# Will this change to a Trainium2 kernel pass its check?

The kernel runs 3 model parts in a row (gemma270, modernb, openelm) on the 8 cores of one Trainium2 chip. It is written with Tile and Bass and kept as a source tree under src/, which a build step joins into one file. The check builds it, runs it in the instruction-level simulator with the race detector on, and compares the outputs with a reference. The source before the change passes.

## The change

~~~diff
--- a/src/common/consts.py
+++ b/src/common/consts.py
@@ -53,7 +53,7 @@
     return pieces
 def gain_columns(core, rows, first, last):
     n = last - first
-    ps = core.arena.bank(7, [n], BF16)
+    ps = core.arena.bank(6, [n], BF16)
     core.nc.tensor.transpose(ps[:, 0:n], rows[0:n], core.tile("ident")[0:n, 0:n])
     core.nc.vector.tensor_copy(core.tile("gains")[:, first:last], ps[:, 0:n])
 def affine(core, out, src, scale, shift):
--- a/src/common/core.py
+++ b/src/common/core.py
@@ -1,4 +1,5 @@
 from src.common.acttable import ActTable
+from src.common.warm import Warm
 class Core:
     def __init__(self, tc, ins, outs, arena, scratch):
         self.tc, self.nc, self.ins, self.outs, self.arena, self.scratch = tc, tc.nc, ins, outs, arena, scratch
@@ -7,6 +8,7 @@
         self.gathered = {}
         self.columns = {}
         self.act = ActTable(self)
+        self.warm = Warm(self)
     def tile(self, name):
         return self.arena.tile(name)
     def tmp(self, tag, shape, dtype, bufs=2):
--- a/src/common/norms.py
+++ b/src/common/norms.py
@@ -20,13 +20,14 @@
     sq = core.tmp(tag, [P, *shape], BF16)
     core.nc.scalar.activation(sq[:], src, ACT.Square)
     return sq
-def rms(core, sums, x, shape, n, eps):
-    column_sums(core, sums, squares(core, x, shape), shape[0])
+def rms(core, sums, x, shape, n, eps, gap=0):
+    last = column_sums(core, sums, squares(core, x, shape), shape[0])
+    core.warm.fill(last, gap)
     return rstd(core, sums, n, eps)
 def rms_scale(core, out, x, gains, sums, n, eps):
     shape = x.shape[1:]
     z = core.tmp("work_a", [P, *shape], F32)
     core.nc.vector.tensor_tensor(z[:], x[:], gains, ALU.mult)
-    r = rms(core, sums, x[:], shape, n, eps)
+    r = rms(core, sums, x[:], shape, n, eps, 800)
     core.nc.vector.tensor_tensor(out[:], z[:], r[:].unsqueeze(1).to_broadcast([P, *shape]), ALU.mult)
 
--- /dev/null
+++ b/src/common/warm.py
@@ -0,0 +1,18 @@
+from src.common.hw import BANK_F32
+from src.common.order import after
+BANK = 7
+COLUMN_NS = 0.5
+class Warm:
+    def __init__(self, core):
+        self.core = core
+        self.out = None
+    def fill(self, last, ns):
+        core = self.core
+        zeros = core.tile("zeros")
+        if self.out is None:
+            self.out = core.arena.bank(BANK, [BANK_F32])
+            core.nc.vector.memset(zeros[:], 0.0)
+        for _ in range(round(ns / COLUMN_NS / BANK_F32)):
+            mm = core.nc.tensor.matmul(self.out[:, 0:BANK_F32], core.tile("ident")[:], zeros[:], start=True, stop=True)
+            after(core, mm, last)
+
--- a/src/gemma270/config.py
+++ b/src/gemma270/config.py
@@ -15,12 +15,12 @@
         self.key_tiles = size // 16
         self.hidden_step = hidden_step
         self.score_banks, self.turn_banks, self.mix_bank = banks["scores"], banks["turn"], banks["mix"]
-        self.out_bank, self.sum_bank = banks["out"], banks["sums"]
-A = Group("A", 0, 64, 4, scores=(4, 5), turn=(0, 7), mix=6, out=3, sums=3)
-B = Group("B", 64, 96, 2, scores=(4, 5, 6, 7), turn=(0, 1), mix=2, out=2, sums=1)
+        self.out_bank, self.sum_bank, self.query_banks = banks["out"], banks["sums"], banks["queries"]
+A = Group("A", 0, 64, 4, scores=(4, 5), turn=(0, 1), mix=6, out=3, sums=3, queries=(6,))
+B = Group("B", 64, 96, 2, scores=(4, 5, 6), turn=(0, 1), mix=2, out=2, sums=1, queries=(6, 2))
 GROUPS = (A, B)
 HIDDEN_BANKS = (0, 1)
-KEY_BANK, VALUE_BANK, QUERY_BANKS = 4, 5, (6, 7)
+KEY_BANK, VALUE_BANK = 4, 5
 G_A, G_QN, G_KN, G_A2, G_M, G_M2 = 0, 10, 14, 18, 28, 38
 def gain_row(ins, name, first, count):
     return ins[f"gemma270_{name}"].rearrange("l (k p) -> (l k) p", p=128), first, count, 1
--- a/src/gemma270/ffn.py
+++ b/src/gemma270/ffn.py
@@ -8,7 +8,7 @@
         self.acc, self.sums = output_bank(core, g)
         self.last = self.product = None
     def add(self):
-        add_normed(self.core, self.g, self.acc, self.sums, G_M2 + 5 * self.i, self.core.tile(f"g{self.i}.eps2{self.g.tag}"))
+        add_normed(self.core, self.g, self.acc, self.sums, self.last, G_M2 + 5 * self.i, self.core.tile(f"g{self.i}.eps2{self.g.tag}"))
     def down(self, f):
         core, s, n = self.core, f"g{self.i}.", self.g.size
         hid, w = core.tile(s + "hid" + self.g.tag), core.stream[f"{s}w_down{f // 4}"]
--- a/src/gemma270/plan.py
+++ b/src/gemma270/plan.py
@@ -2,7 +2,7 @@
 from src.common.hw import BF16, F32, I32
 from src.common.stream import rows_of
 from src.gemma270.config import A, DIM_TILES, GROUPS, HIDDEN_TILES, LAYERS, TOKENS
-STAGES = ["g0.preA", "g0.preB", "g0.attA", "g0.attB", "g0.outA", "g0.outB", "g0.ffnA", "g0.postA", "g1.preA", "g0.ffnB"]
+STAGES = ["g0.preA", "g0.preB", "g0.attA", "g0.outA", "g0.attB", "g0.ffnA", "g0.outB", "g0.postA", "g1.preA", "g0.ffnB"]
 STAGES += ["g1.attA", "g1.preB", "g1.outA", "g1.ffnA", "g1.attB", "g1.postA", "g1.outB", "g1.ffnB", "g1.postB"]
 def buffers():
     n = TOKENS
--- a/src/gemma270/project.py
+++ b/src/gemma270/project.py
@@ -8,11 +8,13 @@
     bank = core.arena.bank(g.out_bank, [DIM_TILES * n])
     own = g.sum_bank == g.out_bank
     return view(bank, DIM_TILES, n), bank[:, DIM_TILES * n : (DIM_TILES + 1) * n] if own else None
-def add_normed(core, g, ps, sums, first_gain, plus=None):
+def add_normed(core, g, ps, sums, last, first_gain, plus=None):
     n, x, v = g.size, core.tile("g.x" + g.tag), core.nc.vector
     shape = [P, DIM_TILES, n]
     sums = core.arena.bank(g.sum_bank, [n])[:, 0:n] if sums is None else sums
-    norms.column_sums(core, sums, norms.squares(core, ps, [DIM_TILES, n]), DIM_TILES)
+    core.warm.fill(last, 500)
+    done = norms.column_sums(core, sums, norms.squares(core, ps, [DIM_TILES, n]), DIM_TILES)
+    core.warm.fill(done, 1500)
     z = core.tmp("work_a", shape, F32)
     v.tensor_tensor(z[:], ps, core.gain_block(first_gain, DIM_TILES, n), ALU.mult)
     r = norms.rstd(core, sums, DIM, EPS, plus=plus)
@@ -23,8 +25,8 @@
     m, w = core.tile(s + "mix" + g.tag), core.stream[s + "w_o"]
     ps, sums = output_bank(core, g)
     for o in range(DIM_TILES):
-        chain(core, ps[:, o, :], [(w[:, 2 * a + e, cols(o)], m[:, e, a, :]) for a in range(4) for e in range(2)])
-    add_normed(core, g, ps, sums, G_A2 + 5 * i)
+        last = chain(core, ps[:, o, :], [(w[:, 2 * a + e, cols(o)], m[:, e, a, :]) for a in range(4) for e in range(2)])
+    add_normed(core, g, ps, sums, last, G_A2 + 5 * i)
     x, h, r, plus = (core.tile(t + g.tag) for t in ("g.x", s + "h2", s + "r2", s + "eps2"))
     core.nc.vector.tensor_tensor(h[:], x[:], core.gain_block(G_M + 5 * i, DIM_TILES, n), ALU.mult)
     sums = core.arena.bank(g.sum_bank, [n])[:, 0:n]
--- a/src/gemma270/qkv.py
+++ b/src/gemma270/qkv.py
@@ -4,7 +4,7 @@
 from src.common.hw import ACT
 from src.common.matmul import chain, cols, project
 from src.common.order import as_written
-from src.gemma270.config import DIM, DIM_TILES, EPS, G_A, G_KN, G_QN, GROUPS, HEAD, KEY_BANK, QUERY_BANKS, VALUE_BANK
+from src.gemma270.config import DIM, DIM_TILES, EPS, G_A, G_KN, G_QN, GROUPS, HEAD, KEY_BANK, VALUE_BANK
 def tables(core, i, kinds="kq"):
     s = f"g{i}."
     cos, sin = core.tile("g.cos"), core.tile("g.sin")
@@ -39,7 +39,7 @@
     heads = 512 // (2 * n)
     c, sn = (core.tile(f"{s}q{x}")[:, :, g.cols] for x in "cs")
     for j, first in enumerate(range(0, 4, heads)):
-        ps = core.arena.bank(QUERY_BANKS[j], [heads * 2 * n])[:, 0 : heads * 2 * n].rearrange("p (h e n) -> p h e n", h=heads, e=2)
+        ps = core.arena.bank(g.query_banks[j], [heads * 2 * n])[:, 0 : heads * 2 * n].rearrange("p (h e n) -> p h e n", h=heads, e=2)
         for a in range(heads):
             for e in range(2):
                 done = project(core, ps[:, a, e, :], core.stream[s + "w_q"], cols(2 * (first + a) + e), h, DIM_TILES)
--- a/src/modernb/attend.py
+++ b/src/modernb/attend.py
@@ -5,20 +5,20 @@
 from src.modernb.config import KEY_TILES, PAIRS
 def scores(core, a):
     q, keys = core.tile("m.q"), core.tile("m.keys")
-    ps = core.arena.bank(a % 4, [512])
+    ps = core.arena.bank(a % 3, [512])
     pick = keys[:, :, a, :].rearrange("p r (j i) -> p j r i", i=16)
     core.nc.tensor.matmul(ps[:, 0:512], q[:, a].rearrange("p s n -> p (s n)"), pick, start=True, stop=False)
     core.nc.tensor.matmul(ps[:, 0:512], core.tile("ident")[:], core.tile("m.mask")[:], start=False, stop=True)
     return ps[:, 0:512]
 def mix(core, a, p):
     nc, vals, out = core.nc, core.tile("m.vals"), core.tile("m.mix")
-    ps = view(core.arena.bank(4 + a % 2, [512], BF16), KEY_TILES, P)
+    ps = view(core.arena.bank(3 + a % 2, [512], BF16), KEY_TILES, P)
     for j in range(KEY_TILES):
         nc.tensor.transpose(ps[:, j, :], p[:, cols(j)], core.tile("ident")[:])
     pt = core.tmp("turned", [P, KEY_TILES, P], BF16)
     copy = nc.vector.tensor_copy if a % 2 else nc.scalar.copy
     copy(pt[:], ps)
-    ps = core.arena.bank(6 + a % 2, [P])
+    ps = core.arena.bank(5 + a % 2, [P])
     chain(core, ps[:, 0:P], [(vals[:, j, cols(a)], pt[:, j, :]) for j in range(KEY_TILES)])
     for half, copy in enumerate((nc.vector.tensor_copy, nc.scalar.copy)):
         rows = slice(64 * half, 64 * half + 64)
--- a/src/modernb/output.py
+++ b/src/modernb/output.py
@@ -4,7 +4,7 @@
 from src.modernb.config import DIM_TILES, TOKENS
 def send(core):
     nc, y, rows = core.nc, core.tile("m.y"), core.tile("m.y_rows")
-    ps = view(core.arena.bank(7, [768], BF16), DIM_TILES, 128)
+    ps = view(core.arena.bank(6, [768], BF16), DIM_TILES, 128)
     for k in range(DIM_TILES):
         nc.tensor.transpose(ps[0:TOKENS, k, :], y[:, k, :], core.tile("ident")[:])
     nc.vector.tensor_copy(rows[:], ps[0:TOKENS].rearrange("p k f -> p (k f)"))
--- a/src/modernb/qkv.py
+++ b/src/modernb/qkv.py
@@ -33,7 +33,7 @@
     nc.gpsimd.memset(q[:], 0.0)
     with as_written(core, "PE"):
         take(core)
-        layer_norm(core, h, core.tile("m.x"), core.tile("m.x"), G_A, (6, 7))
+        layer_norm(core, h, core.tile("m.x"), core.tile("m.x"), G_A, (6, 5))
         a, b, _ = turned(core, 0, w["m.w_k"], h, 1.0)
         nc.vector.tensor_tensor(k[:], a[:], b[:], ALU.add)
         flat = lambda t: t.rearrange("p r k n -> p r (k n)")
--- a/src/openelm/attend.py
+++ b/src/openelm/attend.py
@@ -22,7 +22,7 @@
     pt, pt_new = core.tile("o.pt"), core.tile("o.pt_new")
     own = core.tmp("o_own", [P, SEQS], BF16)
     nc.vector.tensor_scalar(own[0:ROWS], core.tile("owner")[0:ROWS, 0:SEQS], p[:, PAST : PAST + 1], None, ALU.mult)
-    ts = view(core.arena.bank(7, [SLOTS * ROWS]), SLOTS, ROWS)
+    ts = view(core.arena.bank(0, [SLOTS * ROWS]), SLOTS, ROWS)
     for j in range(SLOTS):
         nc.tensor.matmul(ts[0:KEY_PARTS, j, :], p[:, j * KEY_PARTS : (j + 1) * KEY_PARTS], ident, start=True, stop=True)
     nc.vector.tensor_copy(pt[:], ts[0:KEY_PARTS])
--- a/src/openelm/cache.py
+++ b/src/openelm/cache.py
@@ -6,7 +6,7 @@
     return 64 * len(PAIRS[n])
 def key_columns(core, n):
     nc, past, keys = core.nc, core.stream["o.k_past"], core.tile("o.keys")
-    ps = view(core.arena.bank(4 + n % 4, [1024], BF16), SLOTS, KEY_PARTS)
+    ps = view(core.arena.bank(4 + n % 3, [1024], BF16), SLOTS, KEY_PARTS)
     for half, (c, k) in enumerate(PAIRS[n]):
         for j in range(SLOTS):
             out = ps[64 * half : 64 * half + 64, j, :]
--- a/src/openelm/ffn.py
+++ b/src/openelm/ffn.py
@@ -10,7 +10,7 @@
     ex = Exchange(core, [parts], 1)
     first = 0
     for f, m in enumerate(HIDDEN):
-        ps = view(core.arena.bank(4 + f, [2 * ALL_SEQS]), 2, ALL_SEQS)
+        ps = view(core.arena.bank((4, 5, 6, 0)[f], [2 * ALL_SEQS]), 2, ALL_SEQS)
         for j, name in enumerate(("o.w_gate", "o.w_up")):
             chain(core, ps[0:m, j, :], [(w[name][:, k, first : first + m], h[:, k]) for k in range(DIM_TILES)])
         g = core.tmp("act", [P, ALL_SEQS], BF16)
--- a/src/schedule.py
+++ b/src/schedule.py
@@ -18,6 +18,7 @@
         Buf("gains", [88], F32, "load", "end"),
         Buf("ident", [128], BF16, "load", "end"),
         Buf("ones", [128], BF16, "load", "end"),
+        Buf("zeros", [512], BF16, "load", "end"),
         Buf("head_ones", [128], BF16, "load", "end"),
         Buf("turn", [128], BF16, "late", "end"),
         Buf("owner", [4], BF16, "late", "end"),
@@ -80,10 +81,13 @@
     second_layer(core, first)
 def first_layer(core):
     g_attend.attend(core, 0, A)
-    g_attend.attend(core, 0, B)
     g_project.project_out(core, 0, A)
+    ffn = Ffn(core, 0, A).run(0, 8)
+    with behind(core, ffn.last):
+        g_attend.attend(core, 0, B)
+    ffn.run(8, 16)
     g_project.project_out(core, 0, B)
-    Ffn(core, 0, A).run(0, 16).add()
+    ffn.add()
     core.ex = g_qkv.exchange(core, 1)
     g_qkv.tables(core, 1)
     g_qkv.keys_values(core, 1, A, core.ex)
~~~

## Review

The change moves PSUM banks, adds filler matmuls in warm.py, and reorders attend and Ffn in schedule.py. Which lines of src/ place PSUM tiles through arena.bank, and with which bank numbers?

~~~text
$ grep -rnE '\.bank\(|_bank|BANK' src
src/modernb/norm.py:8:    sums = core.arena.bank(banks[0], [TOKENS])[:, 0:TOKENS]
src/modernb/norm.py:12:    sums = core.arena.bank(banks[1], [TOKENS])[:, 0:TOKENS]
src/modernb/output.py:7:    ps = view(core.arena.bank(7, [768], BF16), DIM_TILES, 128)
src/modernb/project.py:8:    ps = view(core.arena.bank(0, [384]), DIM_TILES, TOKENS)
src/modernb/ffn.py:9:        ps = view(core.arena.bank(3 + f % 4, [2 * TOKENS]), 2, TOKENS)
src/modernb/ffn.py:15:    ps = view(core.arena.bank(0, [384]), DIM_TILES, TOKENS)
src/modernb/attend.py:8:    ps = core.arena.bank(a % 4, [512])
src/modernb/attend.py:15:    ps = view(core.arena.bank(4 + a % 2, [512], BF16), KEY_TILES, P)
src/modernb/attend.py:21:    ps = core.arena.bank(6 + a % 2, [P])
src/modernb/load.py:11:    ps = view(core.arena.bank(3, [2 * TOKENS], BF16), 2, TOKENS)
src/modernb/qkv.py:16:    ps = view(core.arena.bank(bank, [384]), DIM_TILES, TOKENS)
src/modernb/qkv.py:24:    ps2 = view(core.arena.bank(bank + 1, [384]), DIM_TILES, TOKENS)
src/modernb/qkv.py:41:        ps = core.arena.bank(2, [1024])
src/common/arena.py:1:from src.common.hw import BANK_BYTES, BANK_F32, BF16, F32, P, width
src/common/arena.py:59:        banks = -(-size // BANK_BYTES)
src/common/arena.py:62:        whole = self.psum.tile([P, banks * BANK_F32 * 4 // width(dtype)], dtype, name=f"b{first}_{self.count}", tag=f"b{first}_{self.count}", offset=first * BANK_BYTES)
src/common/consts.py:56:    ps = core.arena.bank(7, [n], BF16)
src/common/hw.py:7:BANK_BYTES = 2048
src/common/hw.py:8:BANK_F32 = 512
src/gemma270/config.py:17:        self.score_banks, self.turn_banks, self.mix_bank = banks["scores"], banks["turn"], banks["mix"]
src/gemma270/config.py:18:        self.out_bank, self.sum_bank = banks["out"], banks["sums"]
src/gemma270/config.py:22:HIDDEN_BANKS = (0, 1)
src/gemma270/config.py:23:KEY_BANK, VALUE_BANK, QUERY_BANKS = 4, 5, (6, 7)
src/gemma270/output.py:12:        ps = view(core.arena.bank(banks[s], [640], BF16), DIM_TILES, 128)
src/gemma270/project.py:6:def output_bank(core, g):
src/gemma270/project.py:8:    bank = core.arena.bank(g.out_bank, [DIM_TILES * n])
src/gemma270/project.py:9:    own = g.sum_bank == g.out_bank
src/gemma270/project.py:14:    sums = core.arena.bank(g.sum_bank, [n])[:, 0:n] if sums is None else sums
src/gemma270/project.py:24:    ps, sums = output_bank(core, g)
src/gemma270/project.py:30:    sums = core.arena.bank(g.sum_bank, [n])[:, 0:n]
src/gemma270/ffn.py:3:from src.gemma270.config import DIM_TILES, G_M2, HIDDEN_BANKS, HIDDEN_TILES
src/gemma270/ffn.py:4:from src.gemma270.project import add_normed, output_bank
src/gemma270/ffn.py:8:        self.acc, self.sums = output_bank(core, g)
src/gemma270/ffn.py:22:            ps = core.arena.bank(HIDDEN_BANKS[t // step % 2], [step * 2 * n])[:, 0 : step * 2 * n].rearrange("p (f j n) -> p f j n", f=step, j=2)
src/gemma270/attend.py:7:BANK_KEYS = 512
src/gemma270/attend.py:15:    for first in range(0, n, BANK_KEYS):
src/gemma270/attend.py:16:        size = min(BANK_KEYS, n - first)
src/gemma270/attend.py:21:        ps = core.arena.bank(g.score_banks[core.scores % len(g.score_banks)], [size])
src/gemma270/attend.py:35:        ps = view(core.arena.bank(g.turn_banks[core.turns % 2], [512], BF16), 4, P)
src/gemma270/attend.py:41:    ps = view(core.arena.bank(g.mix_bank, [256]), 2, P)
(66 lines in all)
~~~

The list shows bank numbers, cut at 40 of 66 lines, with modernb, gemma270 and common visible; Ffn holds self.acc from output_bank while project_out also calls output_bank. How does the arena place and release PSUM and SBUF tiles?

~~~text
$ cat -n src/common/arena.py | sed -n '1,75p'
1	from src.common.hw import BANK_BYTES, BANK_F32, BF16, F32, P, width
2	SBUF_BYTES = 207 * 1024
3	SCRATCH_BYTES = 29 * 1024
4	class Buf:
5	    def __init__(self, name, shape, dtype, first, last, parts=P):
6	        self.name, self.shape, self.dtype, self.first, self.last, self.parts = name, list(shape), dtype, first, last, parts
7	        size = width(dtype)
8	        for n in shape:
9	            size *= n
10	        self.bytes = -(-size // 32) * 32
11	        self.offset = None
12	def lay_out(bufs, stages):
13	    order = {s: i for i, s in enumerate(stages)}
14	    top, done = 0, []
15	    for b in sorted(bufs, key=lambda b: -b.bytes):
16	        lo, hi = order[b.first], order[b.last]
17	        assert lo <= hi, b.name
18	        near = sorted((d for d in done if order[d.first] <= hi and order[d.last] >= lo), key=lambda d: d.offset)
19	        at = 0
20	        for d in near:
21	            if at + b.bytes <= d.offset:
22	                break
23	            at = max(at, d.offset + d.bytes)
24	        b.offset = at
25	        done.append(b)
26	        top = max(top, at + b.bytes)
27	    return top
28	class Arena:
29	    def __init__(self, tc, stack, bufs, stages):
30	        self.bufs = {b.name: b for b in bufs}
31	        assert len(self.bufs) == len(bufs)
32	        self.fixed = lay_out(bufs, stages)
33	        self.ring_bytes = (SBUF_BYTES - SCRATCH_BYTES - self.fixed) // 64 * 64
34	        print("bytes: fixed", self.fixed, "ring", self.ring_bytes)
35	        assert self.ring_bytes > 0
36	        self.sbuf = stack.enter_context(tc.sbuf_pool(name="arena", bufs=1))
37	        self.psum = stack.enter_context(tc.psum_pool(name="banks", bufs=1))
38	        self.at = 0
39	        self.count = 0
40	        self.tiles = {}
41	    def tile(self, name):
42	        if name not in self.tiles:
43	            b = self.bufs[name]
44	            self.tiles[name] = self.sbuf.tile([b.parts, *b.shape], b.dtype, name=f"a_{b.name}", tag=f"a_{b.name}", offset=b.offset)
45	        return self.tiles[name]
46	    def chunk(self, name, shape, dtype=BF16, parts=P):
47	        size = width(dtype)
48	        for n in shape:
49	            size *= n
50	        size = -(-size // 64) * 64
51	        if self.at + size > self.ring_bytes:
52	            self.at = 0
53	        at, self.at = self.at, self.at + size
54	        return self.sbuf.tile([parts, *shape], dtype, name=f"w_{name}", tag=f"w_{name}", offset=self.fixed + at)
55	    def bank(self, first, shape, dtype=F32, parts=P):
56	        size = width(dtype)
57	        for n in shape:
58	            size *= n
59	        banks = -(-size // BANK_BYTES)
60	        assert first + banks <= 8
61	        self.count += 1
62	        whole = self.psum.tile([P, banks * BANK_F32 * 4 // width(dtype)], dtype, name=f"b{first}_{self.count}", tag=f"b{first}_{self.count}", offset=first * BANK_BYTES)
63	        return whole
64	def view(tile, *dims, parts=P, start=0):
65	    n = 1
66	    for d in dims:
67	        n *= d
68	    flat = tile[0:parts, start : start + n]
69	    if len(dims) == 1:
70	        return flat
71	    names = "abcd"[: len(dims)]
72	    return flat.rearrange(f"p ({' '.join(names)}) -> p {' '.join(names)}", **dict(zip(names, dims)))
~~~

Arena.bank makes a fresh psum.tile per call at a fixed offset, and arena.tile makes each named SBUF tile once. The remaining bank users are unknown. Which lines in openelm place banks or hold bank 7?

~~~text
$ grep -rnE '\.bank\(|_bank\(|banks?\b.*=|BANKS?\b' src/openelm
src/openelm/output.py:9:    total = core.arena.bank(0, [288])
src/openelm/output.py:17:        ps = view(core.arena.bank(1 + half, [768], BF16), 6, 128)
src/openelm/project.py:15:    ps = view(core.arena.bank(1, [36]), DIM_TILES, SEQS)
src/openelm/project.py:23:    r = norms.rms(core, core.arena.bank(2, [SEQS])[:, 0:SEQS], x2, [DIM_TILES, SEQS], DIM, EPS)
src/openelm/ffn.py:13:        ps = view(core.arena.bank(4 + f, [2 * ALL_SEQS]), 2, ALL_SEQS)
src/openelm/ffn.py:20:    ps = view(core.arena.bank(3, [DIM_TILES * ALL_SEQS]), DIM_TILES, ALL_SEQS)
src/openelm/cache.py:9:    ps = view(core.arena.bank(4 + n % 4, [1024], BF16), SLOTS, KEY_PARTS)
src/openelm/attend.py:14:    ps = core.arena.bank(5, [1024])
src/openelm/attend.py:25:    ts = view(core.arena.bank(7, [SLOTS * ROWS]), SLOTS, ROWS)
src/openelm/attend.py:29:    new = core.arena.bank(4, [ROWS])
src/openelm/attend.py:35:    ps = view(core.arena.bank(3, [COUPLES * 8]), COUPLES, 8)
src/openelm/qkv.py:11:    r = norms.rms(core, core.arena.bank(0, [SEQS])[:, 0:SEQS], x[:], [HALF_TILES, SEQS], 768, EPS)
src/openelm/qkv.py:22:    ps = view(core.arena.bank(1, [24]), 8, SEQS)
src/openelm/qkv.py:28:    vs = core.arena.bank(2, [192])
src/openelm/qkv.py:38:    sums = core.arena.bank(3, [24])
src/openelm/qkv.py:44:    turned = core.arena.bank(4, [24])
~~~

openelm uses bank 7 at attend.py 25, ffn.py 13, cache.py 9, each moved by the change, though openelm/attend.py line 14 asks two banks from 5. Which stages does each gemma270 buffer span?

~~~text
$ cat -n src/gemma270/plan.py | sed -n '1,75p'
1	from src.common.arena import Buf
2	from src.common.hw import BF16, F32, I32
3	from src.common.stream import rows_of
4	from src.gemma270.config import A, DIM_TILES, GROUPS, HIDDEN_TILES, LAYERS, TOKENS
5	STAGES = ["g0.preA", "g0.preB", "g0.attA", "g0.attB", "g0.outA", "g0.outB", "g0.ffnA", "g0.postA", "g1.preA", "g0.ffnB"]
6	STAGES += ["g1.attA", "g1.preB", "g1.outA", "g1.ffnA", "g1.attB", "g1.postA", "g1.outB", "g1.ffnB", "g1.postB"]
7	def buffers():
8	    n = TOKENS
9	    b = [
10	        Buf("g.x_rows", [2, 640], BF16, "load", "load", parts=80),
11	        Buf("g.turn_rows", [2, 2, 128], BF16, "load", "load", parts=80),
12	        Buf("g.cos", [n], F32, "load", "g1.preA"),
13	        Buf("g.sin", [n], F32, "load", "g1.preA"),
14	        Buf("g.key_pos", [256], I32, "load", "g0.preB"),
15	        Buf("g.mask", [256], BF16, "g0.preB", "g1.attB"),
16	        Buf("g.y", [DIM_TILES, n], BF16, "g1.postA", "m.out"),
17	    ]
18	    for g in GROUPS:
19	        b.append(Buf("g.x" + g.tag, [DIM_TILES, g.size], F32, "load", "g1.post" + g.tag))
20	        b.append(Buf("g.y_rows" + g.tag, [2, 640], BF16, "g1.postA", "m.out", parts=g.size // 2))
21	    for i in range(LAYERS):
22	        for kind in ("qc", "qs", "kc", "ks"):
23	            b.append(Buf(f"g{i}.{kind}", [2, n], F32, f"g{i}.preA" if i == 0 else "g0.ffnA", f"g{i}.preB"))
24	        for g in GROUPS:
25	            s, t, m = f"g{i}.", g.tag, g.size
26	            early = "load" if i == 0 else "g0.ffnA"
27	            end = "ffn" + t
28	            b += [
29	                Buf(s + "h" + t, [DIM_TILES, m], BF16, s + "pre" + t, s + "pre" + ("B" if i == 0 else t)),
30	                Buf(s + "k" + t, [2, m], BF16, s + "pre" + t, s + "att" + t),
31	                Buf(s + "v" + t, [256], BF16, s + "pre" + t, s + "att" + t, parts=m),
32	                Buf(s + "q" + t, [2, g.blocks, 4, 32], BF16, s + "pre" + t, s + "att" + t),
33	                Buf(s + "qsq" + t, [2, g.blocks, 4, 32], BF16, s + "pre" + t, s + "att" + t),
34	                Buf(s + "rq" + t, [g.blocks], F32, s + "att" + t, s + "att" + t),
35	                Buf(s + "keys" + t, [8, 2, m], BF16, early, s + "attB"),
36	                Buf(s + "vals" + t, [g.key_tiles, 256], BF16, early, s + "attB"),
37	                Buf(s + "mix" + t, [2, 4, m], BF16, s + "att" + t, s + "out" + t),
38	                Buf(s + "h2" + t, [DIM_TILES, m], BF16, s + "out" + t, s + end),
39	                Buf(s + "r2" + t, [m], F32, s + "out" + t, s + end),
40	                Buf(s + "eps2" + t, [m], F32, s + "out" + t, f"g{i}.postA" if g is A else "g1.postB" if i else "g1.preB"),
41	                Buf(s + "hid" + t, [HIDDEN_TILES, m], BF16, s + "ffn" + t, s + end),
42	            ]
43	    return b
44	def weights(ins, i):
45	    w = lambda name: ins[f"gemma270_{name}"][i]
46	    s = f"g{i}."
47	    loads = [
48	        (s + "w_k", rows_of(w("w_k"), 5), [5, 256]),
49	        (s + "w_v", rows_of(w("w_v"), 5), [5, 256]),
50	        (s + "w_q", rows_of(w("w_q"), 5), [5, 1024]),
51	        (s + "w_o", rows_of(w("w_o"), 8), [8, 640]),
52	    ]
53	    for c in range(4):
54	        cols = slice(512 * c, 512 * c + 512)
55	        loads.append((f"{s}w_gate{c}", rows_of(w("w_gate")[:, cols], 5), [5, 512]))
56	        loads.append((f"{s}w_up{c}", rows_of(w("w_up")[:, cols], 5), [5, 512]))
57	        loads.append((f"{s}w_down{c}", rows_of(w("w_down")[cols, :], 4), [4, 640]))
58	    return loads
~~~

The bodies of behind, after and as_written decide part of what the filler matmuls and the nested attend are ordered with. What do these three helpers in order.py add to an instruction?

~~~text
$ cat -n src/common/order.py | sed -n '1,70p'
1	from contextlib import ExitStack, contextmanager
2	from concourse import mybir
3	def ins_of(x):
4	    return getattr(x, "ins", x)
5	def after(core, later, *earlier):
6	    info = mybir.DependencyInfo(mybir.DependencyClass.NoSync, mybir.DependencyReason.DATA)
7	    for e in earlier:
8	        core.tc.add_manual_dep(ins_of(later), ins_of(e).name, info, reason="order set by hand")
9	def as_written(core, *engines):
10	    names = {"PE": mybir.EngineType.PE, "DVE": mybir.EngineType.DVE, "ACT": mybir.EngineType.Activation, "Pool": mybir.EngineType.Pool, "SP": mybir.EngineType.SP}
11	    return core.tc.manual_schedule(engines={names[e] for e in engines})
12	@contextmanager
13	def behind(core, *earlier):
14	    with ExitStack() as stack:
15	        for e in earlier:
16	            stack.enter_context(core.tc.issue_after(ins_of(e)))
17	        yield
~~~

The Ffn class is split by the change into run(0, 8) and run(8, 16) with attend B between. What do run, down and add do, and which tiles do they take?

~~~text
$ cat -n src/gemma270/ffn.py | sed -n '1,60p'
1	from src.common.hw import ACT, ALU, BF16, F32, P
2	from src.common.matmul import cols, project
3	from src.gemma270.config import DIM_TILES, G_M2, HIDDEN_BANKS, HIDDEN_TILES
4	from src.gemma270.project import add_normed, output_bank
5	class Ffn:
6	    def __init__(self, core, i, g):
7	        self.core, self.i, self.g = core, i, g
8	        self.acc, self.sums = output_bank(core, g)
9	        self.last = self.product = None
10	    def add(self):
11	        add_normed(self.core, self.g, self.acc, self.sums, G_M2 + 5 * self.i, self.core.tile(f"g{self.i}.eps2{self.g.tag}"))
12	    def down(self, f):
13	        core, s, n = self.core, f"g{self.i}.", self.g.size
14	        hid, w = core.tile(s + "hid" + self.g.tag), core.stream[f"{s}w_down{f // 4}"]
15	        for o in range(DIM_TILES):
16	            start, stop = f == 0 and o == 0, f == HIDDEN_TILES - 1
17	            self.last = core.nc.tensor.matmul(self.acc[:, o, :], w[:, f % 4, cols(o)], hid[:, f, :], start=start, stop=stop, skip_group_check=True)
18	    def run(self, first, last):
19	        core, s, n, step = self.core, f"g{self.i}.", self.g.size, self.g.hidden_step
20	        h, hid, r = (core.tile(s + t + self.g.tag) for t in ("h2", "hid", "r2"))
21	        for t in range(first, last, step):
22	            ps = core.arena.bank(HIDDEN_BANKS[t // step % 2], [step * 2 * n])[:, 0 : step * 2 * n].rearrange("p (f j n) -> p f j n", f=step, j=2)
23	            for f in range(step):
24	                c, at = (t + f) // 4, cols((t + f) % 4)
25	                project(core, ps[:, f, 0, :], core.stream[f"{s}w_gate{c}"], at, h, DIM_TILES)
26	                project(core, ps[:, f, 1, :], core.stream[f"{s}w_up{c}"], at, h, DIM_TILES)
27	            a = core.tmp("act", [P, step, n], BF16)
28	            gate = core.tmp("gate", [P, step, n], F32)
29	            core.nc.vector.tensor_tensor(gate[:], ps[:, :, 0, :], r[:].unsqueeze(1).to_broadcast([P, step, n]), ALU.mult)
30	            core.act(a[:], gate[:], ACT.Gelu_apprx_tanh)
31	            self.product = core.nc.vector.tensor_tensor(hid[:, t : t + step, :], a[:], ps[:, :, 1, :], ALU.mult)
32	            for f in range(t - step, t):
33	                if f >= 0:
34	                    self.down(f)
35	        if last == HIDDEN_TILES:
36	            for f in range(HIDDEN_TILES - step, HIDDEN_TILES):
37	                self.down(f)
38	        return self
~~~

Attend B now stands between two halves of Ffn A and shares some banks with it. Which banks, SBUF tiles and engines does gemma270 attend use, and in which order?

~~~text
$ cat -n src/gemma270/attend.py | sed -n '1,80p'
1	from src.common import softmax
2	from src.common.arena import view
3	from src.common.hw import BF16, P
4	from src.common.matmul import chain
5	from src.gemma270.config import A, B
6	from src.gemma270.qkv import row_scales
7	BANK_KEYS = 512
8	def key_tile(j):
9	    return (A, j) if j < A.key_tiles else (B, j - A.key_tiles)
10	def scores(core, i, g, b):
11	    s = f"g{i}."
12	    q = core.tile(s + "q" + g.tag)[:, :, b - g.first_block]
13	    n = 256 * (b + 1)
14	    out = []
15	    for first in range(0, n, BANK_KEYS):
16	        size = min(BANK_KEYS, n - first)
17	        masked = first + size == n
18	        owner, j = key_tile(first // P)
19	        keys = core.tile(s + "keys" + owner.tag)
20	        pick = lambda e: keys[:, :, e, 16 * j : 16 * j + size // 8].rearrange("p r (j i) -> p j r i", i=16)
21	        ps = core.arena.bank(g.score_banks[core.scores % len(g.score_banks)], [size])
22	        core.scores += 1
23	        for e in range(2):
24	            core.nc.tensor.matmul(ps[:, 0:size], q[:, e].rearrange("p h q -> p (h q)"), pick(e), start=e == 0, stop=e == 1 and not masked)
25	        if masked:
26	            core.nc.tensor.matmul(ps[:, size - 256 : size], core.tile("ident")[:], core.tile("g.mask")[:], start=False, stop=True)
27	        out.append(ps[:, 0:size])
28	    return out
29	def mix(core, i, g, b, p):
30	    nc, s = core.nc, f"g{i}."
31	    tiles = 2 * (b + 1)
32	    pt = core.tmp("turned", [P, 10, P], BF16)
33	    for first in range(0, tiles, 4):
34	        size = min(4, tiles - first)
35	        ps = view(core.arena.bank(g.turn_banks[core.turns % 2], [512], BF16), 4, P)
36	        for j in range(size):
37	            nc.tensor.transpose(ps[:, j, :], p[:, (first + j) * P : (first + j + 1) * P], core.tile("ident")[:])
38	        copy = nc.vector.tensor_copy if core.turns % 2 else nc.scalar.copy
39	        copy(pt[:, first : first + size, :], ps[:, 0:size, :])
40	        core.turns += 1
41	    ps = view(core.arena.bank(g.mix_bank, [256]), 2, P)
42	    for e in range(2):
43	        pairs = []
44	        for j in range(tiles):
45	            owner, t = key_tile(j)
46	            pairs.append((core.tile(s + "vals" + owner.tag)[:, t, e * P : (e + 1) * P], pt[:, j, :]))
47	        chain(core, ps[:, e, :], pairs)
48	    first = 32 * (b - g.first_block)
49	    out = core.tile(s + "mix" + g.tag)[:, :, :, first : first + 32]
50	    copy = nc.vector.tensor_copy if b % 2 else nc.scalar.copy
51	    copy(out, ps.rearrange("p e (h q) -> p e h q", h=4))
52	def attend(core, i, g):
53	    row_scales(core, i, g)
54	    core.turns = core.scores = 0
55	    waiting = None
56	    rq = core.tile(f"g{i}.rq{g.tag}")
57	    for b in range(g.first_block, g.first_block + g.blocks):
58	        parts = scores(core, i, g, b)
59	        p = core.tmp("probs", [P, 1280], BF16)
60	        outs = [p[:, BANK_KEYS * c : BANK_KEYS * c + x.shape[1]] for c, x in enumerate(parts)]
61	        inv = softmax.exponentials(core, outs, parts, rq[:, b - g.first_block : b - g.first_block + 1])
62	        softmax.normalize(core, outs, inv)
63	        if waiting:
64	            mix(core, i, g, *waiting)
65	        waiting = (b, p)
66	    mix(core, i, g, *waiting)
~~~

Ffn.run writes hid before attend B now, while plan.py line 5 plus the change puts attB ahead of ffnA, so hidA (ffnA only) may take bytes of attB-ending keys, vals, q. Other hazards: bank 7 reuse, banks 0 and 1 shared by Ffn and attend, ring size. Sizes in gemma270 plan.py depend on A, B, blocks, key_tiles and TOKENS. Which values does config.py give?

~~~text
$ cat -n src/gemma270/config.py | sed -n '1,45p'
1	LAYERS = 2
2	DIM_TILES = 5
3	DIM = 640
4	HEADS = 4
5	HEAD = 256
6	HIDDEN_TILES = 16
7	EPS = 1e-6
8	TOKENS = 160
9	class Group:
10	    def __init__(self, tag, first, size, hidden_step, **banks):
11	        self.tag, self.first, self.size = tag, first, size
12	        self.cols = slice(first, first + size)
13	        self.blocks = size // 32
14	        self.first_block = first // 32
15	        self.key_tiles = size // 16
16	        self.hidden_step = hidden_step
17	        self.score_banks, self.turn_banks, self.mix_bank = banks["scores"], banks["turn"], banks["mix"]
18	        self.out_bank, self.sum_bank = banks["out"], banks["sums"]
19	A = Group("A", 0, 64, 4, scores=(4, 5), turn=(0, 7), mix=6, out=3, sums=3)
20	B = Group("B", 64, 96, 2, scores=(4, 5, 6, 7), turn=(0, 1), mix=2, out=2, sums=1)
21	GROUPS = (A, B)
22	HIDDEN_BANKS = (0, 1)
23	KEY_BANK, VALUE_BANK, QUERY_BANKS = 4, 5, (6, 7)
24	G_A, G_QN, G_KN, G_A2, G_M, G_M2 = 0, 10, 14, 18, 28, 38
25	def gain_row(ins, name, first, count):
26	    return ins[f"gemma270_{name}"].rearrange("l (k p) -> (l k) p", p=128), first, count, 1
27	def early_gains(ins):
28	    return [gain_row(ins, *x) for x in (("g_a", G_A, 10), ("g_kn", G_KN, 4), ("g_qn", G_QN, 4))]
29	def late_gains(ins):
30	    return [gain_row(ins, *x) for x in (("g_a2", G_A2, 10), ("g_m", G_M, 10), ("g_m2", G_M2, 10))]
~~~

Layout: first fit puts g0.keysB at 0 to 3072; at stage ffnA its neighbours there start at 3072 (g1.keysB), so g0.hidA likely lands at 0 to 2048 over keysB. Do the pages on Tile say how tiles placed at a fixed offset are released, and in which order they wait?

~~~text
$ grep -rnE 'offset=|overlap|same bytes|fixed offset|issue_after|manual_schedule' docs
(library or docs, not printed)
~~~

That grep pointed to docs/trainium-docs/programming-models/02-tile.md lines 29 to 62, on tiles placed by hand that may overlap, with a wait at a tile's first write. Which users does that first write wait for, and what happens to a later read of the older tile?

~~~text
$ cat -n docs/trainium-docs/programming-models/02-tile.md | sed -n '26,72p'
(library or docs, not printed)
~~~

02-tile.md line 48 says a tile's first write waits for the last use of tiles written earlier on its bytes. So hidA's first write would wait for keysB's last read in attend B, if both lie at offset 0. How does the library define issue_after?

~~~text
$ grep -rnE 'def issue_after|issue_after\(|Deadlock detected|def generate_releases' lib/concourse
(library or docs, not printed)
~~~

The grep pointed to tile.py line 1707 for issue_after. Is issue_after a real dependency for each instruction of the body, or only a scheduling preference?

~~~text
$ cat -n lib/concourse/tile.py | sed -n '1700,1750p'
(library or docs, not printed)
~~~

Lines 1707 to 1724 show a NoSync edge for instructions on the engine of ins, so PE work of attend B queues behind ffn.last, a tensor.matmul. attend.py lines 19 and 24 show attend reading the keys tiles. Release placement rests on 02-tile.md line 48. hidA at 0 to 2048 lies over g0.keysB at 0 to 3072. Does the check stop on this cycle?

## Verdict

1. The change runs Ffn A tiles 0 to 8 before attend B and queues attend B behind ffn.last, but plan.py puts g0.attB before g0.ffnA.
2. lay_out (arena.py 12 to 27): g0.keysB, 8*2*96*2 = 3072 bytes, lives load to attB and is the first buffer of its size, at 0. For hidA, 16*64*2 = 2048 bytes, ffnA only, the lowest neighbour is g1.keysB at 3072, so 0 is free: it lies over keysB.
3. Before, attend B was traced before Ffn A, so keysB had had its last use.
4. Now hidA's first write (ffn.py 31) waits for keysB's last use (02-tile.md line 48), the layer 0 attend B scores (attend.py 19 and 24). Those matmuls queue behind ffn.last (tile.py 1707 to 1724), which is down(3) and reads hidA (ffn.py 17). The cycle is hidA, attend B, down(3), hidA.
5. Bank 7: the bank sites printed outside the diff's edits do not take it; Warm keeps one tile. Acc A in bank 3 is clear of attend B's 0, 1, 2, 4, 5, 6.
6. Open: the ring shift from zeros, since fixed bytes were not summed; it weighs less than the cycle.

Forecast: deadlock.

## The check

~~~text
tile_stack_gemma270_modernb_openelm.py: 42 modules, 1426 lines
E   concourse.bass_interp.DeadlockException: Deadlock detected!
E   Tile w_o.v_past_3270 (needed by I-4622, InstRemoteWaitInc from src/common/stream.py:16) is waiting for a slot of tag 'w_o.v_past' (without tag= or offset=, a tile's tag is its name) of pool 'arena' (bufs=1); live tiles on the bytes of that tag's free slots: w_g1.w_down0_473, w_g1.w_up0_468.
E   Tile w_g1.w_gate3_508 (needed by I-4567, InstRemoteWaitInc from src/common/stream.py:16) is waiting for a slot of tag 'w_g1.w_gate3' (without tag= or offset=, a tile's tag is its name) of pool 'arena' (bufs=1); live tiles on the bytes of that tag's free slots: w_g0.w_o_159.
E   Tile a_g0.hidA_849 (needed by I-896, InstTensorTensor from src/gemma270/ffn.py:31) is waiting for a slot of tag 'a_g0.hidA' (without tag= or offset=, a tile's tag is its name) of pool 'arena' (bufs=1); live tiles on the bytes of that tag's free slots: a_g0.keysB_236.
E   If tiles on the same bytes must be live at the same time, give one of them other bytes, for example with offset= or a larger ring window.
Core 0 deadlocked waiting for tile slot w_o.v_past_3270 (space=SB, bytes=1179648, tag=Some("w_o.v_past_arena_95")) in I-4622
Core 0 deadlocked waiting for tile slot w_g1.w_gate3_508 (space=SB, bytes=655360, tag=Some("w_g1.w_gate3_arena_95")) in I-4567
Core 0 deadlocked waiting for tile slot a_g0.hidA_849 (space=SB, bytes=262144, tag=Some("a_g0.hidA_arena_95")) in I-896
Core 0 deadlocked waiting for tile slot a_g0.hidA_849 (space=SB, bytes=262144, tag=Some("a_g0.hidA_arena_95")) in I-942
(cores stuck: [0]; every core's waits and its program are in check.log)
1 failed
~~~

## Finding the cause

The message names hidA waiting on keysB from ffn.py:31, as forecast; w_gate3 waiting on g0.w_o and v_past waiting on g1 weights are queued behind it, likely as consequences. Which byte totals does check.log print, and which tiles does it list as waiting?

~~~text
$ grep -rnE 'bytes: fixed|waiting for tile slot|is waiting for a slot|I-942\b|I-896\b' check.log
130:Core 0, ins I-943, InstMatmult from src/gemma270/ffn.py:17 deadlocked waiting for instruction I-896, InstTensorTensor from src/gemma270/ffn.py:31 to complete in instruction I-943
131:Core 0, ins I-944, InstMatmult from src/gemma270/ffn.py:17 deadlocked waiting for instruction I-896, InstTensorTensor from src/gemma270/ffn.py:31 to complete in instruction I-944
133:Core 0, ins I-945, InstMatmult from src/gemma270/ffn.py:17 deadlocked waiting for instruction I-896, InstTensorTensor from src/gemma270/ffn.py:31 to complete in instruction I-945
136:Core 0, ins I-946, InstMatmult from src/gemma270/ffn.py:17 deadlocked waiting for instruction I-896, InstTensorTensor from src/gemma270/ffn.py:31 to complete in instruction I-946
140:Core 0, ins I-947, InstMatmult from src/gemma270/ffn.py:17 deadlocked waiting for instruction I-896, InstTensorTensor from src/gemma270/ffn.py:31 to complete in instruction I-947
145:Core 0, ins I-948, InstMatmult from src/gemma270/ffn.py:17 deadlocked waiting for instruction I-896, InstTensorTensor from src/gemma270/ffn.py:31 to complete in instruction I-948
151:Core 0, ins I-949, InstMatmult from src/gemma270/ffn.py:17 deadlocked waiting for instruction I-896, InstTensorTensor from src/gemma270/ffn.py:31 to complete in instruction I-949
157:Core 0, ins I-950, InstMatmult from src/gemma270/ffn.py:17 deadlocked waiting for instruction I-896, InstTensorTensor from src/gemma270/ffn.py:31 to complete in instruction I-950
163:Core 0, ins I-951, InstMatmult from src/gemma270/ffn.py:17 deadlocked waiting for instruction I-896, InstTensorTensor from src/gemma270/ffn.py:31 to complete in instruction I-951
169:Core 0, ins I-952, InstMatmult from src/gemma270/ffn.py:17 deadlocked waiting for instruction I-896, InstTensorTensor from src/gemma270/ffn.py:31 to complete in instruction I-952
175:Core 0, ins I-953, InstMatmult from src/gemma270/ffn.py:17 deadlocked waiting for instruction I-896, InstTensorTensor from src/gemma270/ffn.py:31 to complete in instruction I-953
181:Core 0, ins I-954, InstMatmult from src/gemma270/ffn.py:17 deadlocked waiting for instruction I-896, InstTensorTensor from src/gemma270/ffn.py:31 to complete in instruction I-954
187:Core 0, ins I-955, InstMatmult from src/gemma270/ffn.py:17 deadlocked waiting for instruction I-896, InstTensorTensor from src/gemma270/ffn.py:31 to complete in instruction I-955
193:Core 0, ins I-956, InstMatmult from src/gemma270/ffn.py:17 deadlocked waiting for instruction I-896, InstTensorTensor from src/gemma270/ffn.py:31 to complete in instruction I-956
199:Core 0, ins I-957, InstMatmult from src/gemma270/ffn.py:17 deadlocked waiting for instruction I-896, InstTensorTensor from src/gemma270/ffn.py:31 to complete in instruction I-957
205:Core 0, ins I-958, InstMatmult from src/gemma270/ffn.py:17 deadlocked waiting for instruction I-896, InstTensorTensor from src/gemma270/ffn.py:31 to complete in instruction I-958
[cut]
~~~

The log shows the down matmuls of ffn.py:17 waiting for the product of ffn.py:31, that is I-896 on hidA. The lifetime of hidA in plan.py line 41 decides its bytes. Does the kernel pass when hidA of layer 0 is kept apart from buffers that live until g0.attB?

The message names a_g0.hidA, needed at ffn.py:31, waiting for bytes held by a_g0.keysB. In plan.py g0.attB comes before g0.ffnA, while first_layer in schedule.py runs Ffn A tiles 0 to 8 before attend B. Line 41 gives hidA the stage ffnA alone, so lay_out puts its 2048 bytes at 0, over keysB's 3072 bytes, which live to g0.attB. The product of ffn.py:31 waits for the last keysB read; the score matmuls of attend B are queued behind ffn.last; that down matmul of ffn.py:17 waits for the product. The ring entries follow: g1.w_gate3 waits for g0.w_o, which the later project_out for B still reads. Starting layer 0's hidA at g0.attB keeps it off every buffer of that stage, with the new order intact.

~~~diff
--- a/src/gemma270/plan.py
+++ b/src/gemma270/plan.py
@@ -38,7 +38,7 @@
                 Buf(s + "h2" + t, [DIM_TILES, m], BF16, s + "out" + t, s + end),
                 Buf(s + "r2" + t, [m], F32, s + "out" + t, s + end),
                 Buf(s + "eps2" + t, [m], F32, s + "out" + t, f"g{i}.postA" if g is A else "g1.postB" if i else "g1.preB"),
-                Buf(s + "hid" + t, [HIDDEN_TILES, m], BF16, s + "ffn" + t, s + end),
+                Buf(s + "hid" + t, [HIDDEN_TILES, m], BF16, "g0.attB" if i == 0 and g is A else s + "ffn" + t, s + end),
             ]
     return b
 def weights(ins, i):
~~~

The check likely passes. By first fit hidA likely moves to bytes 12800 to 14848, clear of keysB and valsB, so its first write no longer waits for attend B, and g1.w_gate3 gets the bytes of g0.w_o after project_out for B. A further fault from the filler matmuls is the remaining risk.

~~~text
tile_stack_gemma270_modernb_openelm.py: 42 modules, 1426 lines
Relative error of output 0 in the simulator: 5.274e-03
Relative error of output 1 in the simulator: 6.055e-03
Relative error of output 2 in the simulator: 6.312e-03
1 passed
~~~

## Why

In the changed schedule.py, Ffn A tiles 0 to 8 are traced before attend B, yet plan.py starts hidA's span at g0.ffnA, after g0.attB. lay_out thus put g0.hidA over g0.keysB, and Tile's scheduler stopped at the build, naming keysB as live on the bytes the product at ffn.py:31 needs. The scores of attend B, which read keysB, were queued behind ffn.last, a matmul at ffn.py:17 that reads hidA: a cycle. Starting layer 0's hidA at g0.attB was the one edit, and the check passed; no run varied the queueing alone. In layer 0, a hidA span starting after g0.attB failed with hidA's first write traced before attend B and held with it traced after; with the write traced before, a span starting at g0.attB held.

Read before the verdict: src/common/arena.py:1-75, src/gemma270/plan.py:1-75, src/common/order.py:1-70, src/gemma270/ffn.py:1-60, src/gemma270/attend.py:1-80, src/gemma270/config.py:1-45, docs/trainium-docs/programming-models/02-tile.md:26-72, lib/concourse/tile.py:1700-1750.
